# Will this change to a Trainium2 kernel pass its check?

The kernel runs 3 model parts in a row (loftr, citri, dsdec) on the 8 cores of one Trainium2 chip. It is written with Tile and Bass and kept as a source tree under src/, which a build step joins into one file. The check builds it, runs it in the instruction-level simulator with the race detector on, and compares the outputs with a reference. The source before the change passes.

## The change

~~~diff
--- a/src/citri/conv.py
+++ b/src/citri/conv.py
@@ -1,13 +1,7 @@
 from src.citri.config import CONV_N, FIRST, OWN_IN, OWN_OUT, TAPS
 from src.common.ops import OP, spread
 BANKS = (0, 1, 7)
-def diagonals(k, n, b):
-    k.nc.vector.wait_ge(k.act, n.act)
-    k.nc.vector.wait_ge(k.pool, 2)
-    for j in range(TAPS):
-        k.nc.vector.tensor_scalar(k.a.diag[:, b, j, :], k.a.ident[:], k.a.vc2[:, j * 8 + b:j * 8 + b + 1], None, OP.mult).then_inc(k.dve, 1)
-    return n._replace(dve=n.dve + TAPS)
-def diagonals_on_pool(k, n, blocks, act):
+def diagonals(k, n, blocks, act):
     k.nc.gpsimd.wait_ge(k.act, act)
     for b in blocks:
         taps = k.a.vc2[:, 0:88].rearrange("p (j b) -> p j b", b=8)[:, :, b]
@@ -16,17 +10,15 @@
     return n._replace(pool=n.pool + len(blocks))
 def edges(k, n):
     nc, a = k.nc, k.a
-    nc.gpsimd.wait_ge(k.act, n.act)
-    nc.gpsimd.wait_ge(k.dve, n.dve)
+    for engine, sem, first, m, e in ((nc.vector, k.dve, 128, 5, 2), (nc.gpsimd, k.pool, 122, 6, 3)):
+        engine.wait_ge(k.act, n.act)
+        engine.wait_ge(k.dve, n.dve)
+        engine.tensor_scalar(a.y0c[:, :, first:first + m], a.y0c[:, :, first:first + m], a.edge[:, e:e + 1], None, OP.mult).then_inc(sem, 1)
     at = 0
     for first, m in (*OWN_IN, (150, 32)):
         nc.gpsimd.tensor_copy(a.y0o[:, :, at:at + m], a.y0c[:, :, first:first + m]).then_inc(k.pool, 1)
         at += m
-    nc.vector.wait_ge(k.act, n.act)
-    nc.vector.wait_ge(k.dve, n.dve)
-    for first, m, e in ((128, 5, 2), (122, 6, 3)):
-        nc.vector.tensor_scalar(a.y0c[:, :, first:first + m], a.y0c[:, :, first:first + m], a.edge[:, e:e + 1], None, OP.mult).then_inc(k.dve, 1)
-    return n._replace(dve=n.dve + 2, pool=n.pool + 3)
+    return n._replace(dve=n.dve + 1, pool=n.pool + 4)
 def run(k, n):
     nc, a = k.nc, k.a
     for b in range(8):
--- a/src/citri/load.py
+++ b/src/citri/load.py
@@ -1,5 +1,5 @@
 from src.common import consts, stream
-WUP, WDOWN, WSQ, WEX = 6, (10, 11, 14, 15), 12, 13
+WUP, WDOWN, WSQ, WEX = 4, (8, 9, 12, 13), 10, 11
 PIECES = ((0, 6), (6, 8), (8, 12), (12, 16))
 def second(k, start, counts):
     a, ins = k.a, k.ins
@@ -13,7 +13,8 @@
     consts.rows(k.nc.gpsimd, k.small[2], k.a.vr2b, [k.ins["citri_" + v] for v in ("g_a0", "b_a0", "b_up0", "b_down0", "b_sq0", "b_ex0", "ls0")])
 def taps(k, n):
     k.nc.tensor.wait_ge(k.small[1], 16)
-    return consts.turn(k, n, k.a.vr2, 88, 6, k.a.vc2[:, 0:88])
+    k.nc.tensor.wait_ge(k.act, n.act)
+    return consts.turn(k, n, k.a.vr2, 88, 0, k.a.vc2[:, 0:88])
 def columns(k, n):
     k.nc.tensor.wait_ge(k.small[2], 112)
     n = consts.turn(k, n, k.a.vr2b, 57, 2, k.a.vc2[:, 88:145])
--- a/src/citri/norm.py
+++ b/src/citri/norm.py
@@ -1,6 +1,6 @@
 from src.citri import conv
 from src.citri.config import VEC
-from src.common import norms
+from src.common import consts, norms
 def run(k, n, pe):
     nc, a = k.nc, k.a
     for i, (engine, copy, sem) in enumerate(((nc.scalar, nc.scalar.copy, k.act), (nc.vector, nc.vector.tensor_copy, k.dve), (nc.scalar, nc.scalar.copy, k.act))):
@@ -8,13 +8,16 @@
         for src, b, c, m in conv.parts(a, i):
             copy(a.ub[:, b, c], src).then_inc(sem, 1)
     n = n._replace(act=n.act + 4, dve=n.dve + 2)
+    consts.warm(k, 2, 8)
     nc.tensor.wait_ge(k.act, n.act)
     nc.tensor.wait_ge(k.dve, n.dve)
     n = norms.mean(k, n, a.ones10[:], 2, 128, [a.ub[:, b, :] for b in range(8)], a.mu2[:])
+    consts.warm(k, 6, 24)
     spans = (slice(0, 3), slice(3, 6), slice(6, 8))
     n = norms.center(k, n, [(src, a.c2[:, b, c], a.mu2[:, c], m) for i in range(3) for src, b, c, m in conv.parts(a, i)],
                      [(a.c2[:, s, :], a.c2q[:, s, :], 2 * i + 2) for i, s in enumerate(spans)])
     n = norms.deviation(k, n, a.ones10[:], 3, 128, [(a.c2q[:, b, :], n.act - 2 + b // 3) for b in range(8)], a.eps[:, 1:2], a.rs3[:])
+    consts.warm(k, 6, 18)
     g, s = VEC["g_a"], VEC["b_a"]
     return norms.scale(k, n, a.c2, a.rs3[:], a.h3, ((0, 1, 2, 3), (4, 5, 6, 7)), a.vc2[:, g:g + 8], a.vc2[:, s:s + 8])
 
--- a/src/common/arena.py
+++ b/src/common/arena.py
@@ -12,8 +12,8 @@
     return out, base
 CONST = [
     ("ident", [128, 128], BF), ("ones5", [128, 128], BF), ("ones10", [128, 128], BF), ("ones11", [128, 128], BF),
-    ("onesrow", [1, 512], BF), ("edge", [128, 4], F32), ("eps", [128, 2], F32), ("brow", [1, 4, 512], BF),
-    ("vr1", [36, 128], BF), ("vc1", [128, 36], F32), ("vr2", [88, 128], BF), ("vr2b", [57, 128], BF), ("vc2", [128, 145], F32),
+    ("e0", [128, 182], BF), ("edge", [128, 4], F32), ("eps", [128, 2], F32), ("brow", [128, 4, 512], BF),
+    ("vr1", [8, 128], BF), ("vr1b", [20, 128], BF), ("vc1", [128, 28], F32), ("vr2", [88, 128], BF), ("vr2b", [57, 128], BF), ("vc2", [128, 145], F32),
     ("vr3", [32, 128], BF), ("vc3", [128, 32], F32), ("turn", [64, 64], BF), ("gc", [6, 512], BF), ("cs", [64, 2], F32), ("csb", [64, 2], BF),
 ]
 ACT1 = [
--- a/src/common/consts.py
+++ b/src/common/consts.py
@@ -4,16 +4,23 @@
 from src.loftr.config import ROWS
 def fixed(k, n):
     nc, a = k.nc, k.a
-    for t, v in ((a.ones5[:], 1 / 512), (a.onesrow[:], 1.0), (a.eps[:, 0:1], 1e-5), (a.eps[:, 1:2], 1e-6), (a.ones10[:], 1 / 1024), (a.ones11[:], 1 / 2048)):
+    for t, v in ((a.ones5[:], 1 / 512), (a.brow[:], 0.0), (a.e0[:], 0.0)):
+        nc.vector.memset(t, v).then_inc(k.dve, 1)
+    nc.vector.wait_ge(k.dve, n.dve + 3)
+    for t, v in ((a.e0[0:1, :], 1.0), (a.eps[:, 0:1], 1e-5), (a.eps[:, 1:2], 1e-6)):
         nc.vector.memset(t, v).then_inc(k.dve, 1)
     nc.gpsimd.memset(a.ident[:], 0.0).then_inc(k.pool, 1)
     nc.gpsimd.wait_ge(k.pool, n.pool + 1)
     nc.gpsimd.affine_select(out=a.ident[:], in_=a.ident[:], compare_op=OP.not_equal, fill=1.0, base=0, pattern=[[-1, 128]], channel_multiplier=1).then_inc(k.pool, 1)
     return n._replace(dve=n.dve + 6, pool=n.pool + 2)
-def warm(k, count):
+def means(k, n):
+    for t, v in ((k.a.ones10[:], 1 / 1024), (k.a.ones11[:], 1 / 2048)):
+        k.nc.vector.memset(t, v).then_inc(k.dve, 1)
+    return n._replace(dve=n.dve + 2)
+def warm(k, bank, count):
     for i in range(count):
-        k.nc.tensor.matmul(k.a.f32(3)[:, 0:128], k.a.ones5[:], k.a.ones5[:], start=True, stop=True)
-def edges(k, pid):
+        k.nc.tensor.matmul(k.a.f32(bank)[:, 0:128], k.a.ones5[:], k.a.ones5[:], start=True, stop=True)
+def edges(k, engine, pid):
     table = np.ones((8, 128, 4), np.float32)
     own = np.zeros(256, np.float32)
     for first, count, before, after in ROWS:
@@ -22,7 +29,7 @@
     table[0, :, 2] = 0
     table[7, :, 3] = 0
     masks = k.nc.inline_tensor(table, name="masks")
-    k.nc.scalar.dma_start(out=k.a.edge[:], in_=masks[bass.ds(pid, 1), :, :].rearrange("o p f -> (o p) f")).then_inc(k.small[4], 16)
+    engine.dma_start(out=k.a.edge[:], in_=masks[bass.ds(pid, 1), :, :].rearrange("o p f -> (o p) f")).then_inc(k.small[4], 16)
 def rows(engine, sem, tile, vectors):
     at = 0
     for v in vectors:
--- a/src/common/kernel.py
+++ b/src/common/kernel.py
@@ -9,7 +9,7 @@
         self.a = Arena(tc.nc)
         self.pe, self.act, self.dve, self.pool = (tc.alloc_semaphore(f"at_{n}") for n in Counts._fields)
         self.ring = [tc.alloc_semaphore(f"ring{i}") for i in range(RING)]
-        self.small = [tc.alloc_semaphore(f"small{i}") for i in range(8)]
+        self.small = [tc.alloc_semaphore(f"small{i}") for i in range(11)]
         self.fin = [tc.alloc_semaphore(f"fin{i}") for i in range(9)]
         self.mark = [tc.alloc_semaphore(f"mark{i}") for i in range(8)]
 def close(k, n, fin):
--- a/src/dsdec/load.py
+++ b/src/dsdec/load.py
@@ -1,6 +1,6 @@
 from src.common import consts
 from src.common.ops import OP
-WQ, WKV, WUK, LAT, ROT, WGATE, WUV, WO, WUP, WDOWN = 16, 17, 18, 19, 22, 23, 24, 28, 29, 30
+WQ, WKV, WUK, LAT, ROT, WGATE, WUV, WO, WUP, WDOWN = 14, 15, 16, 17, 20, 21, 22, 26, 27, 28
 def vectors(k):
     a, ins, pool = k.a, k.ins, k.nc.gpsimd
     consts.rows(pool, k.small[3], a.vr3, [ins["dsdec_g_a"], ins["dsdec_g_m"]])
--- a/src/loftr/kv.py
+++ b/src/loftr/kv.py
@@ -1,41 +1,36 @@
-from src.common import stream
 from src.common.ops import AF, OP
 from src.loftr.config import TILES
-from src.loftr.load import WK, WV
-def project(k, n):
+KEYS, VALUES = (2, 3), (6, 7)
+def project(k, n, t, h):
     nc, a = k.nc, k.a
-    nc.tensor.wait_ge(k.dve, 2)
-    for i, (w, load, row, bank) in enumerate(((a.wk, WK, 0, 2), (a.wv, WV, 1, 4))):
-        for t, (first, m) in enumerate(TILES):
-            out = a.f32(bank + t)[:m, :]
-            nc.tensor.matmul(out, a.onesrow[0:1, 0:m], a.brow[0:1, row, :], start=True, stop=False)
-            if i == t == 0:
-                nc.tensor.wait_ge(k.act, n.act)
-                nc.tensor.wait_ge(k.dve, n.dve)
-            if t == 0:
-                stream.wait(nc.tensor, k, load)
-            for b in range(4):
-                ins = nc.tensor.matmul(out, a.hT[:, b, first:first + m], w[:, b, :], start=False, stop=b == 3)
-            ins.then_inc(k.pe, 1)
-    return n._replace(pe=n.pe + 4)
-def activate(k, n):
+    first, m = TILES[t]
+    for i, (w, sem, bank) in enumerate(((a.wk, k.small[8], KEYS[t]), (a.wv, k.small[9], VALUES[t]))):
+        out = a.f32(bank)[:m, :]
+        nc.tensor.wait_ge(sem, 32)
+        nc.tensor.matmul(out, a.e0[:, 0:m], a.brow[:, i, :], start=True, stop=False)
+        for b in range(4):
+            if i == 0:
+                nc.tensor.wait_ge(*((k.act, h.act - (5, 1)[t] + b) if b < 2 else (k.dve, h.dve - (4, 1)[t] + b - 2)))
+            ins = nc.tensor.matmul(out, a.hT[:, b, first:first + m], w[:, b, :], start=False, stop=b == 3)
+        ins.then_inc(k.pe, 1)
+    return n._replace(pe=n.pe + 2)
+def activate(k, n, pe):
     nc, a = k.nc, k.a
     nc.vector.wait_ge(k.small[4], 16)
     nc.scalar.wait_ge(k.small[4], 16)
     for t, (first, m) in enumerate(TILES):
         nc.vector.tensor_copy(a.vv[:m, t, :, 64:65], a.edge[:m, t:t + 1].unsqueeze(1).broadcast_to([m, 4, 1])).then_inc(k.dve, 1)
     for t, (first, m) in enumerate(TILES):
-        nc.vector.wait_ge(k.pe, n.pe - 3 + t)
-        nc.vector.tensor_scalar(a.neg[:m, t, :], a.f32(2 + t)[:m, :], 0.0, None, OP.min).then_inc(k.dve, 1)
-    for t, (first, m) in enumerate(TILES):
-        p = a.f32(2 + t)[:m, :]
-        nc.scalar.wait_ge(k.dve, n.dve + 3 + t)
+        p = a.f32(KEYS[t])[:m, :]
+        nc.vector.wait_ge(k.pe, pe[t] - 1)
+        nc.vector.tensor_scalar(a.neg[:m, t, :], p, 0.0, None, OP.min).then_inc(k.dve, 1)
+        nc.scalar.wait_ge(k.dve, n.dve + 2 * t + 3)
         nc.scalar.activation(out=a.ek[:m, t, :], in_=a.neg[:m, t, :], func=AF.Exp).then_inc(k.act, 1)
         nc.vector.wait_ge(k.act, n.act + 3 * t + 1)
         nc.vector.scalar_tensor_tensor(a.kk[:m, t, :], p, 0.0, a.ek[:m, t, :], OP.max, OP.add).then_inc(k.dve, 1)
-        v = a.f32(4 + t)[:m, :].rearrange("p (g c) -> p g c", g=4)
+        v = a.f32(VALUES[t])[:m, :].rearrange("p (g c) -> p g c", g=4)
         mask = a.edge[:m, t:t + 1]
-        nc.scalar.wait_ge(k.pe, n.pe - 1 + t)
+        nc.scalar.wait_ge(k.pe, pe[t])
         nc.scalar.activation(out=a.vv[:m, t, :, 0:64], in_=v[:, :, 0:64], func=AF.Copy, scale=mask).then_inc(k.act, 1)
         nc.scalar.activation(out=a.vv[:m, t, :, 65:129], in_=v[:, :, 64:128], func=AF.Copy, scale=mask).then_inc(k.act, 1)
     return n._replace(act=n.act + 6, dve=n.dve + 6)
--- a/src/loftr/load.py
+++ b/src/loftr/load.py
@@ -1,29 +1,31 @@
 import concourse.bass as bass
 from src.common import consts, stream
-WK, WV, WQ, WO, WMUP, WMDOWN = range(6)
-def weights(k, names):
+WQ, WO, WMUP, WMDOWN = range(4)
+def weights(k, *names):
     tiles = dict(w_k=k.a.wk, w_v=k.a.wv, w_q=k.a.wq, w_o=k.a.wo, w_mup=k.a.wmup, w_mdown=k.a.wmdown)
     return [(tiles[name][:], k.ins["loftr_" + name].rearrange("(b p) c -> p b c", p=128), ()) for name in names]
 def start(k):
-    a, ins = k.a, k.ins
-    x, pid = ins["loftr_x"], k.nc.scalar.partition_id()
+    a, ins, sp, act = k.a, k.ins, k.nc.sync, k.nc.scalar
+    x, pid = ins["loftr_x"], sp.partition_id()
+    def bias(engine, sem, i, name):
+        engine.dma_start(out=a.brow[0:1, i, :], in_=ins["loftr_" + name].rearrange("(o c) -> o c", o=1)).then_inc(sem, 16)
     for at, tile, first, n in ((pid * 116 + 90, 0, 0, 128), ((pid * 12 + 91) % 96, 1, 0, 5), (pid * 12, 1, 5, 17), (pid * 32 + 1024, 1, 22, 32)):
-        k.nc.scalar.dma_start(out=a.x[first:first + n, tile, :], in_=x[bass.ds(at, n), :]).then_inc(k.small[5 + tile], 16)
-    consts.edges(k, pid)
-    sp, sem = k.nc.sync, k.small[0]
-    def bias(i, name):
-        sp.dma_start(out=a.brow[0:1, i, :], in_=ins["loftr_" + name].rearrange("(o c) -> o c", o=1)).then_inc(sem, 16)
-    stream.run(k, WK, weights(k, ["w_k"]))
-    consts.rows(sp, sem, a.vr1, [ins["loftr_g_a"], ins["loftr_b_a"]])
-    bias(0, "b_k")
-    bias(1, "b_v")
-    stream.run(k, WV, weights(k, ["w_v"]))
-    bias(2, "b_q")
-    consts.rows(sp, sem, a.vr1[8:], [ins["loftr_" + v] for v in ("g_m", "b_m", "b_mup", "b_mdown")])
-    bias(3, "b_o")
-    stream.run(k, WQ, weights(k, ["w_q", "w_o", "w_mup", "w_mdown"]))
+        sp.dma_start(out=a.x[first:first + n, tile, :], in_=x[bass.ds(at, n), :]).then_inc(k.small[5 + tile], 16)
+    consts.edges(k, sp, pid)
+    consts.rows(act, k.small[0], a.vr1, [ins["loftr_g_a"], ins["loftr_b_a"]])
+    act.wait_ge(k.dve, 2)
+    for i, (sem, w, b) in enumerate(((k.small[8], "w_k", "b_k"), (k.small[9], "w_v", "b_v"))):
+        ((out, src, _),) = weights(k, w)
+        act.dma_start(out=out, in_=src).then_inc(sem, 16)
+        bias(act, sem, i, b)
+    act.preload_act_table_set("natural_log_exp_and_others")
+    sp.wait_ge(k.dve, 2)
+    bias(sp, k.small[7], 2, "b_q")
+    bias(sp, k.small[7], 3, "b_o")
+    stream.run(k, WQ, weights(k, "w_q"))
+    consts.rows(sp, k.small[7], a.vr1b, [ins["loftr_" + v] for v in ("g_m", "b_m", "b_mup", "b_mdown")])
+    stream.run(k, WO, weights(k, "w_o", "w_mup", "w_mdown"))
 def columns(k, n):
-    k.nc.tensor.wait_ge(k.small[0], 160)
-    k.nc.tensor.wait_ge(k.pool, 2)
-    return consts.turn(k, n, k.a.vr1, 28, 7, k.a.vc1[:, 0:28])
+    k.nc.tensor.wait_ge(k.small[7], 96)
+    return consts.turn(k, n, k.a.vr1b, 20, 6, k.a.vc1[:, 8:28])
 
--- a/src/loftr/mlp.py
+++ b/src/loftr/mlp.py
@@ -1,4 +1,4 @@
-from src.common import norms, stream
+from src.common import consts, norms, stream
 from src.common.ops import AF, OP
 from src.loftr.config import NP, VEC
 from src.loftr.load import WMDOWN, WMUP
@@ -10,12 +10,15 @@
     nc.scalar.wait_ge(k.pe, n.pe)
     nc.scalar.copy(a.x1b[:, 2:4, :], half[1]).then_inc(k.act, 1)
     n = n._replace(act=n.act + 1, dve=n.dve + 1)
+    consts.warm(k, 1, 6)
     nc.tensor.wait_ge(k.act, n.act)
     nc.tensor.wait_ge(k.dve, n.dve)
     n = norms.mean(k, n, a.ones5[:], 7, NP, [a.x1b[:, b, :] for b in range(4)], a.mu1[:])
+    consts.warm(k, 1, 16)
     n = norms.center(k, n, [(half[h], a.c1[:, 2 * h:2 * h + 2, :], a.mu1[:], 2) for h in range(2)],
                      [(a.c1[:, 2 * h:2 * h + 2, :], a.c1q[:, 2 * h:2 * h + 2, :], h + 1) for h in range(2)])
     n = norms.deviation(k, n, a.ones5[:], 0, NP, [(a.c1q[:, b, :], n.act - 1 + b // 2) for b in range(4)], a.eps[:, 0:1], a.rs2[:])
+    consts.warm(k, 1, 16)
     return norms.scale(k, n, a.c1, a.rs2[:], a.h2, ((0, 1), (2, 3)), a.vc1[:, VEC["g_m"]:VEC["g_m"] + 4], a.vc1[:, VEC["b_m"]:VEC["b_m"] + 4])
 def up(k, n):
     nc, a = k.nc, k.a
@@ -35,6 +38,7 @@
 def down(k, n):
     nc, a = k.nc, k.a
     stream.wait(nc.tensor, k, WMDOWN)
+    nc.scalar.preload_act_table_set("natural_log_exp_and_others")
     for o in range(4):
         at = (o % 2) * NP
         out = a.f32(5 + o // 2)[:, at:at + NP]
--- a/src/loftr/norm.py
+++ b/src/loftr/norm.py
@@ -1,33 +1,51 @@
+from src.common import consts
 from src.common.ops import AF, OP
-from src.loftr.config import NP, TILES, VEC
+from src.loftr.config import TILES, VEC
 def run(k, n):
     nc, a = k.nc, k.a
-    for t, (first, m) in enumerate(TILES):
+    g, s = VEC["g_a"], VEC["b_a"]
+    def stats(t, m):
+        at = n.dve + 3 * t
         nc.vector.wait_ge(k.small[5 + t], (16, 48)[t])
         nc.vector.bn_stats(out=a.st1[:m, t, :], in_=a.x[:m, t, :]).then_inc(k.dve, 1)
-        nc.vector.wait_ge(k.dve, n.dve + 2 * t + 1)
+        nc.vector.wait_ge(k.dve, at + 1)
         nc.vector.bn_aggr(out=a.mv1[:m, t, :], in_=a.st1[:m, t, :]).then_inc(k.dve, 1)
-    for t, (first, m) in enumerate(TILES):
-        nc.scalar.wait_ge(k.dve, n.dve + 2 * t + 2)
+        nc.scalar.wait_ge(k.dve, at + 2)
         nc.scalar.activation(out=a.rs1[:m, t:t + 1], in_=a.mv1[:m, t, 1:2], func=AF.Ln, bias=a.eps[:m, 0:1]).then_inc(k.act, 1)
-        nc.scalar.wait_ge(k.act, n.act + 2 * t + 1)
+        nc.scalar.wait_ge(k.act, n.act + 5 * t + 1)
         nc.scalar.activation(out=a.rs1[:m, t:t + 1], in_=a.rs1[:m, t:t + 1], func=AF.Exp, scale=-0.5).then_inc(k.act, 1)
-        nc.vector.wait_ge(k.act, n.act + 2 * t + 2)
+    def rows(t, m):
+        nc.vector.wait_ge(k.act, n.act + 5 * t + 2)
         nc.vector.tensor_scalar(a.xh[:m, t, :], a.x[:m, t, :], a.mv1[:m, t, 0:1], a.rs1[:m, t:t + 1], OP.subtract, OP.mult).then_inc(k.dve, 1)
-        nc.tensor.wait_ge(k.dve, n.dve + 5 + t)
+        nc.tensor.wait_ge(k.dve, n.dve + 5 * t + 3)
         for b in range(4):
-            at = (b % 2) * NP + first
-            ins = nc.tensor.transpose(a.bf(b // 2)[:, at:at + m], a.xh[:m, t, b * 128:b * 128 + 128], a.ident[:m, :m])
+            ins = nc.tensor.transpose(a.bf(4 * t + b // 2)[:, b % 2 * 128:b % 2 * 128 + m], a.xh[:m, t, b * 128:b * 128 + 128], a.ident[:m, :m])
         ins.then_inc(k.pe, 1)
-    g, s = VEC["g_a"], VEC["b_a"]
+    def blocks(t, first, m, half):
+        for b in (2 * half, 2 * half + 1):
+            src = a.bf(4 * t + half)[:, b % 2 * 128:b % 2 * 128 + m]
+            out, gain, bias = a.hT[:, b, first:first + m], a.vc1[:, g + b:g + b + 1], a.vc1[:, s + b:s + b + 1]
+            if half == 0:
+                nc.scalar.activation(out=out, in_=src, func=AF.Identity, scale=gain, bias=bias).then_inc(k.act, 1)
+            else:
+                nc.vector.tensor_scalar(out, src, gain, bias, OP.mult, OP.add).then_inc(k.dve, 1)
+    (f0, m0), (f1, m1) = TILES
+    stats(0, m0)
+    nc.tensor.wait_ge(k.small[0], 32)
+    nc.tensor.wait_ge(k.pool, 2)
+    consts.turn(k, n, a.vr1, 8, 7, a.vc1[:, 0:8])
+    rows(0, m0)
     nc.scalar.wait_ge(k.pe, n.pe + 2)
+    nc.scalar.wait_ge(k.act, n.act + 3)
+    blocks(0, f0, m0, 0)
+    stats(1, m1)
     nc.vector.wait_ge(k.pe, n.pe + 2)
-    nc.vector.wait_ge(k.act, n.act)
-    for b in range(4):
-        src = a.bf(b // 2)[:, (b % 2) * NP:(b % 2) * NP + NP]
-        if b < 2:
-            nc.scalar.activation(out=a.hT[:, b, :], in_=src, func=AF.Identity, scale=a.vc1[:, g + b:g + b + 1], bias=a.vc1[:, s + b:s + b + 1]).then_inc(k.act, 1)
-        else:
-            nc.vector.tensor_scalar(a.hT[:, b, :], src, a.vc1[:, g + b:g + b + 1], a.vc1[:, s + b:s + b + 1], OP.mult, OP.add).then_inc(k.dve, 1)
-    return n._replace(pe=n.pe + 2, act=n.act + 6, dve=n.dve + 8)
+    nc.vector.wait_ge(k.act, n.act + 3)
+    blocks(0, f0, m0, 1)
+    rows(1, m1)
+    nc.scalar.wait_ge(k.pe, n.pe + 3)
+    blocks(1, f1, m1, 0)
+    nc.vector.wait_ge(k.pe, n.pe + 3)
+    blocks(1, f1, m1, 1)
+    return n._replace(pe=n.pe + 3, act=n.act + 9, dve=n.dve + 10)
 
--- a/src/loftr/oproj.py
+++ b/src/loftr/oproj.py
@@ -10,7 +10,7 @@
         c = slice(b * 128, b * 128 + 128)
         for t, (first, m) in enumerate(TILES):
             add(b, a.x[:m, t, c], a.ident[:m, :m], start=b % 2 == 0 and t == 0, cols=slice(first, first + m))
-        add(b, a.brow[0:1, 3, c], a.onesrow[0:1, 0:NP])
+        add(b, a.brow[:, 3, c], a.e0[:])
     stream.wait(nc.tensor, k, WO)
     for h in range(2):
         nc.tensor.wait_ge(k.dve, n.dve - 1 + h)
--- a/src/loftr/query.py
+++ b/src/loftr/query.py
@@ -5,22 +5,23 @@
 def project(k, n):
     nc, a = k.nc, k.a
     stream.wait(nc.tensor, k, WQ)
+    nc.tensor.wait_ge(k.small[7], 96)
     for h in range(2):
         for b in (2 * h, 2 * h + 1):
-            out = a.f32(6 + h)[:, (b % 2) * NP:(b % 2) * NP + NP]
-            nc.tensor.matmul(out, a.brow[0:1, 2, b * 128:b * 128 + 128], a.onesrow[0:1, 0:NP], start=True, stop=False)
+            out = a.f32(4 + h)[:, (b % 2) * NP:(b % 2) * NP + NP]
+            nc.tensor.matmul(out, a.brow[:, 2, b * 128:b * 128 + 128], a.e0[:], start=True, stop=False)
             for i in range(4):
                 ins = nc.tensor.matmul(out, a.wq[:, i, b * 128:b * 128 + 128], a.hT[:, i, :], start=False, stop=i == 3)
         ins.then_inc(k.pe, 1)
     for h in range(2):
         nc.vector.wait_ge(k.pe, n.pe + h + 1)
-        nc.vector.tensor_scalar(a.neg[:, h, 0:2 * NP], a.f32(6 + h)[:, 0:2 * NP], 0.0, None, OP.min).then_inc(k.dve, 1)
+        nc.vector.tensor_scalar(a.neg[:, h, 0:2 * NP], a.f32(4 + h)[:, 0:2 * NP], 0.0, None, OP.min).then_inc(k.dve, 1)
     for h in range(2):
         ek = a.ek[:, h, 0:2 * NP]
         nc.scalar.wait_ge(k.dve, n.dve + h + 1)
         nc.scalar.activation(out=ek, in_=a.neg[:, h, 0:2 * NP], func=AF.Exp).then_inc(k.act, 1)
         nc.vector.wait_ge(k.act, n.act + h + 1)
-        nc.vector.scalar_tensor_tensor(a.qT[:, 2 * h:2 * h + 2, :].rearrange("p b c -> p (b c)"), a.f32(6 + h)[:, 0:2 * NP], 0.0, ek, OP.max, OP.add).then_inc(k.dve, 1)
+        nc.vector.scalar_tensor_tensor(a.qT[:, 2 * h:2 * h + 2, :].rearrange("p b c -> p (b c)"), a.f32(4 + h)[:, 0:2 * NP], 0.0, ek, OP.max, OP.add).then_inc(k.dve, 1)
     return n._replace(pe=n.pe + 2, act=n.act + 2, dve=n.dve + 4)
 def mix(k, n):
     nc, a = k.nc, k.a
--- a/src/schedule.py
+++ b/src/schedule.py
@@ -15,36 +15,34 @@
     done |= {(k.mark[m], value): k.a.pick(name, "") for m, value, name in ready}
     return k.tc.tile_critical(name=f"section{i}", done=done)
 def first(k):
-    with section(k, 0, "01234567", "ident ones5 ones10 ones11 onesrow eps edge x vr1 brow vc1 xh st1 mv1 rs1 hT neg ek kk vv qT sn sd wk wv wq wo wmup wmdown "
+    with section(k, 0, "01234567", "ident ones5 ones10 ones11 e0 eps edge x vr1 vr1b brow vc1 xh st1 mv1 rs1 hT neg ek kk vv qT sn sd wk wv wq wo wmup wmdown "
                  "vr2 vr2b vc2 gl diag vr3 gc csb", (0, 4, "ssend")):
         load.start(k)
-        k.nc.scalar.preload_act_table_set("natural_log_exp_and_others")
         n = consts.fixed(k, START)
         k.nc.tensor.wait_ge(k.dve, 1)
-        consts.warm(k, 36)
+        consts.warm(k, 3, 60)
         load2.vectors(k)
         load3.vectors(k)
-        n = load.columns(k, n)
+        n = h = norm.run(k, n)
+        n = t0 = kv.project(k, n, 0, h)
         n = taps = load2.taps(k, n)
-        n = norm.run(k, n)
-        n = kv.project(k, n)
-        n = conv.diagonals(k, n, 1)
-        n = kv.activate(k, n)
+        n = t1 = kv.project(k, n, 1, h)
+        n = kv.activate(k, n, (t0.pe, t1.pe))
         n = kv.state(k, n, k.mark[0])
         n = query.project(k, n)
         n = load2.columns(k, n)
-        n = conv.diagonals(k, n, 2)
+        n = load.columns(k, n)
+        n = consts.means(k, n)
         n = state.blank(k, n)
-        n = conv.diagonals_on_pool(k, n, (0,), taps.act)
-        k.nc.tensor.wait_ge(k.dve, n.dve - 11)
-        consts.warm(k, 24)
+        n = conv.diagonals(k, n, (0, 1), taps.act)
+        consts.warm(k, 3, 24)
         close(k, n, k.fin[0])
     return n
 def second(k, n):
-    with section(k, 1, "01234567", "ident onesrow eps edge sall sn sd qT neg mixT x brow wo x1b mu1 c1 c1q rs2 h2 vc1 vc2 diag wmup hid1 wmdown wup wdown wsq wex y0c y0o ones5 "
+    with section(k, 1, "01234567", "ident e0 ones5 eps edge sall sn sd qT neg mixT x brow wo x1b mu1 c1 c1q rs2 h2 vc1 vc2 diag wmup hid1 wmdown wup wdown wsq wex y0c y0o "
                  "vr3 vc3 csb cs turn"):
         n = load3.columns(k, n)
-        n = conv.diagonals_on_pool(k, n, (3, 4, 5, 6), 0)
+        n = conv.diagonals(k, n, range(2, 8), 0)
         n = t = state.total(k, n)
         n = query.mix(k, n)
         q = n
@@ -52,14 +50,13 @@
         n = mlp.norm(k, n)
         n = u = mlp.up(k, n)
         n = load3.turn(k, n)
-        n = conv.diagonals(k, n, 7)
         n = mlp.down(k, n)
         stream.run(k, load2.WUP, load2.second(k, t.pe, (q.pe, o.pe, u.pe, n.pe)))
         n = conv.edges(k, n)
         close(k, n, k.fin[1])
     return n
 def third(k, n):
-    with section(k, 2, "01234567", "ident eps diag y0c y0o y0r ub mu2 ones10 c2 c2q rs3 h3 vc2 wup hid2 wdown yT ysum ysb wsq wq3 wkv wuk wukT lat latT qs qpad",
+    with section(k, 2, "01234567", "ident eps diag y0c y0o y0r ub mu2 ones10 c2 c2q rs3 h3 vc2 wup hid2 wdown yT ysum ysb wsq wq3 wkv wuk wukT lat latT qs qpad ones5",
                  (1, 3, "e2s")):
         n = c = conv.run(k, n)
         n = t = out.turn(k, n)
@@ -97,7 +94,7 @@
         stream.run(k, load3.WUV, load3.fifth(k, (k.dve, p.dve)))
         k.nc.tensor.wait_ge(k.act, p.act)
         k.nc.tensor.wait_ge(k.dve, p.dve)
-        n = latent.run(k, n, k.small[7])
+        n = latent.run(k, n, k.small[10])
         at = []
         for t in range(2):
             for s in (1, 0):
@@ -113,7 +110,7 @@
             n = w = attend.weights(k, n, t, shifted[t])
             n = d = softmax.divide(k, n, k.a.P[:, t, :], k.a.smx[:, t, :], w.act)
             n = attend.turn(k, n, t, d.dve)
-        n = attend.context(k, n, k.small[7])
+        n = attend.context(k, n, k.small[10])
         n = attend.mix(k, n, k.mark[4])
         close(k, n, k.fin[4])
     return n, here
~~~

## Review

The change renumbers weight loads, moves biases to full-width matmuls, adds warm matmuls and splits the first norm. In what order do the sections of src/schedule.py call the loads, norms, projections and diagonals, and what names does each section hold?

~~~text
$ cat -n src/schedule.py | sed -n '1,75p'
1	from src.citri import conv, ffn, gate
2	from src.citri import load as load2
3	from src.citri import norm as norm2
4	from src.citri import out as out2
5	from src.common import consts, exchange, softmax, stream
6	from src.common.kernel import CLOSERS, START, close
7	from src.dsdec import attend, cache, final, latent
8	from src.dsdec import ffn as ffn3
9	from src.dsdec import load as load3
10	from src.dsdec import query as query3
11	from src.dsdec.config import SCALE
12	from src.loftr import kv, load, mlp, norm, oproj, out, query, state
13	def section(k, i, banks, names, *ready):
14	    done = {(k.fin[i], CLOSERS): k.a.pick(names, banks)}
15	    done |= {(k.mark[m], value): k.a.pick(name, "") for m, value, name in ready}
16	    return k.tc.tile_critical(name=f"section{i}", done=done)
17	def first(k):
18	    with section(k, 0, "01234567", "ident ones5 ones10 ones11 onesrow eps edge x vr1 brow vc1 xh st1 mv1 rs1 hT neg ek kk vv qT sn sd wk wv wq wo wmup wmdown "
19	                 "vr2 vr2b vc2 gl diag vr3 gc csb", (0, 4, "ssend")):
20	        load.start(k)
21	        k.nc.scalar.preload_act_table_set("natural_log_exp_and_others")
22	        n = consts.fixed(k, START)
23	        k.nc.tensor.wait_ge(k.dve, 1)
24	        consts.warm(k, 36)
25	        load2.vectors(k)
26	        load3.vectors(k)
27	        n = load.columns(k, n)
28	        n = taps = load2.taps(k, n)
29	        n = norm.run(k, n)
30	        n = kv.project(k, n)
31	        n = conv.diagonals(k, n, 1)
32	        n = kv.activate(k, n)
33	        n = kv.state(k, n, k.mark[0])
34	        n = query.project(k, n)
35	        n = load2.columns(k, n)
36	        n = conv.diagonals(k, n, 2)
37	        n = state.blank(k, n)
38	        n = conv.diagonals_on_pool(k, n, (0,), taps.act)
39	        k.nc.tensor.wait_ge(k.dve, n.dve - 11)
40	        consts.warm(k, 24)
41	        close(k, n, k.fin[0])
42	    return n
43	def second(k, n):
44	    with section(k, 1, "01234567", "ident onesrow eps edge sall sn sd qT neg mixT x brow wo x1b mu1 c1 c1q rs2 h2 vc1 vc2 diag wmup hid1 wmdown wup wdown wsq wex y0c y0o ones5 "
45	                 "vr3 vc3 csb cs turn"):
46	        n = load3.columns(k, n)
47	        n = conv.diagonals_on_pool(k, n, (3, 4, 5, 6), 0)
48	        n = t = state.total(k, n)
49	        n = query.mix(k, n)
50	        q = n
51	        n = o = oproj.run(k, n)
52	        n = mlp.norm(k, n)
53	        n = u = mlp.up(k, n)
54	        n = load3.turn(k, n)
55	        n = conv.diagonals(k, n, 7)
56	        n = mlp.down(k, n)
57	        stream.run(k, load2.WUP, load2.second(k, t.pe, (q.pe, o.pe, u.pe, n.pe)))
58	        n = conv.edges(k, n)
59	        close(k, n, k.fin[1])
60	    return n
61	def third(k, n):
62	    with section(k, 2, "01234567", "ident eps diag y0c y0o y0r ub mu2 ones10 c2 c2q rs3 h3 vc2 wup hid2 wdown yT ysum ysb wsq wq3 wkv wuk wukT lat latT qs qpad",
63	                 (1, 3, "e2s")):
64	        n = c = conv.run(k, n)
65	        n = t = out.turn(k, n)
66	        n = norm2.run(k, n, c.pe)
67	        n = load3.blank(k, n)
68	        n = ffn.up(k, n)
69	        stream.run(k, load3.WQ, load3.early(k))
70	        n = out.copy(k, n, t.pe)
71	        n = ffn.down(k, n)
72	        n = gate.squeeze(k, n, k.mark[1])
73	        n = cache.keys(k, n)
74	        n = cache.latents(k, n, 0, ((3, 5, 7), (4, 6, 1)), ((k.act, n.act), (k.dve, n.dve)))
75	        close(k, n, k.fin[2])
~~~

The change touches src/common/consts.py, where fixed, warm, edges, rows and turn live. How does turn allocate its bank, wait and count, and which engine copies its result?

~~~text
$ cat -n src/common/consts.py | sed -n '1,37p'
1	import concourse.bass as bass
2	import numpy as np
3	from src.common.ops import AF, OP
4	from src.loftr.config import ROWS
5	def fixed(k, n):
6	    nc, a = k.nc, k.a
7	    for t, v in ((a.ones5[:], 1 / 512), (a.onesrow[:], 1.0), (a.eps[:, 0:1], 1e-5), (a.eps[:, 1:2], 1e-6), (a.ones10[:], 1 / 1024), (a.ones11[:], 1 / 2048)):
8	        nc.vector.memset(t, v).then_inc(k.dve, 1)
9	    nc.gpsimd.memset(a.ident[:], 0.0).then_inc(k.pool, 1)
10	    nc.gpsimd.wait_ge(k.pool, n.pool + 1)
11	    nc.gpsimd.affine_select(out=a.ident[:], in_=a.ident[:], compare_op=OP.not_equal, fill=1.0, base=0, pattern=[[-1, 128]], channel_multiplier=1).then_inc(k.pool, 1)
12	    return n._replace(dve=n.dve + 6, pool=n.pool + 2)
13	def warm(k, count):
14	    for i in range(count):
15	        k.nc.tensor.matmul(k.a.f32(3)[:, 0:128], k.a.ones5[:], k.a.ones5[:], start=True, stop=True)
16	def edges(k, pid):
17	    table = np.ones((8, 128, 4), np.float32)
18	    own = np.zeros(256, np.float32)
19	    for first, count, before, after in ROWS:
20	        own[first + before:first + count - after] = 1
21	    table[:, :, 0], table[:, :, 1] = own[:128], own[128:]
22	    table[0, :, 2] = 0
23	    table[7, :, 3] = 0
24	    masks = k.nc.inline_tensor(table, name="masks")
25	    k.nc.scalar.dma_start(out=k.a.edge[:], in_=masks[bass.ds(pid, 1), :, :].rearrange("o p f -> (o p) f")).then_inc(k.small[4], 16)
26	def rows(engine, sem, tile, vectors):
27	    at = 0
28	    for v in vectors:
29	        flat = v.rearrange("(r c) -> r c", c=128) if len(v.shape) == 1 else v.rearrange("j (b c) -> (j b) c", c=128)
30	        engine.dma_start(out=tile[at:at + flat.shape[0], :], in_=flat).then_inc(sem, 16)
31	        at += flat.shape[0]
32	def turn(k, n, rows, count, bank, out):
33	    nc, a = k.nc, k.a
34	    nc.tensor.transpose(a.bf(bank)[:, 0:count], rows[0:count, :], a.ident[0:count, 0:count]).then_inc(k.pe, 1)
35	    nc.scalar.wait_ge(k.pe, n.pe + 1)
36	    nc.scalar.activation(out=out, in_=a.bf(bank)[:, 0:count], func=AF.Copy).then_inc(k.act, 1)
37	    return n._replace(pe=n.pe + 1, act=n.act + 1)
~~~

The change renumbers the loads. How does src/common/stream.py map a load number to a ring semaphore and a threshold?

~~~text
$ cat -n src/common/stream.py | sed -n '1,11p'
1	from src.common.kernel import RING
2	def run(k, first, loads):
3	    sp = k.nc.sync
4	    for i, (out, src, credits) in enumerate(loads, first):
5	        if i >= RING:
6	            sp.wait_ge(k.ring[i % RING], 16 * (i // RING))
7	        for sem, value in credits:
8	            sp.wait_ge(sem, value)
9	        sp.dma_start(out=out, in_=src).then_inc(k.ring[i % RING], 16)
10	def wait(engine, k, i):
11	    engine.wait_ge(k.ring[i % RING], 16 * (i // RING + 1))
~~~

Hazards to settle: warm and turn banks 0, 1, 2, 3, 6, 7 overwriting unread values; the dropped wait on n.dve - 11; pool edges; moved counts; renumbered ring loads; small[7]; brow and e0 fills; table preloads. The diff shows conv's BANKS 0, 1, 7, and that edges scales columns 128 to 132 and 122 to 127. What are OWN_IN, TILES, NP, RING, CLOSERS, START and the other constants in upper case over src?

~~~text
$ grep -rnE '^(OWN|CONV|FIRST|TAPS|TILES|NP|ROWS|VEC|RING|CLOSERS|START|Counts|AF|OP|BF|CAST|[A-Z_, ]+ =)' src
src/citri/config.py:1:TAPS, CH, HID = 11, 1024, 2048
src/citri/config.py:2:OWN_IN, OWN_OUT = ((6, 116), (133, 12)), ((0, 116), (127, 12))
src/citri/config.py:3:FIRST = 1
src/citri/config.py:4:CONV_N = 139
src/citri/config.py:5:NEXT = slice(117, 128, 2)
src/citri/config.py:6:VEC = dict(taps=0, g_a=88, b_a=96, b_up=104, b_down=120, b_sq=128, b_ex=129, ls=137)
src/citri/conv.py:3:BANKS = (0, 1, 7)
src/citri/load.py:2:WUP, WDOWN, WSQ, WEX = 6, (10, 11, 14, 15), 12, 13
src/citri/load.py:3:PIECES = ((0, 6), (6, 8), (8, 12), (12, 16))
src/main.py:3:CORES = ("core_a", "core_b", "hbm")
src/common/arena.py:2:BASE, END = 16640, 229344
src/common/arena.py:3:BANKS = 8
src/common/arena.py:13:CONST = [
src/common/arena.py:26:KEEP = [("y0c", [128, 4, 182], BF), ("y0o", [128, 4, 160], BF), ("y0r", [128, 2, 512], BF)]
src/common/arena.py:51:DIAG = [("diag", [128, 8, 11, 128], BF)]
src/common/arena.py:52:DIAGB = [("latT", [128, 6, 4, 513], BF)]
src/common/arena.py:53:OWN = [("wq3", [128, 16, 384], BF), ("wsq", [128, 8, 128], BF), ("wex", [128, 1024], BF), ("lat", [128, 6, 4, 512], BF), ("rot", [128, 6, 4, 64], BF),
src/common/arena.py:55:LATE = [("wdown3", [128, 24, 256], BF)]
src/common/ops.py:2:BF, F32 = mybir.dt.bfloat16, mybir.dt.float32
src/common/ops.py:3:AF = mybir.ActivationFunctionType
src/common/ops.py:4:OP = mybir.AluOpType
src/common/ops.py:5:AX = mybir.AxisListType
src/common/exchange.py:4:CHIP_ARMS = 128
src/common/exchange.py:5:EVERY = [list(range(8))]
src/common/exchange.py:11:GATHER = dict(repeat="R p f -> S p R f")
src/common/kernel.py:3:Counts = namedtuple("Counts", "pe act dve pool")
src/common/kernel.py:4:START = Counts(0, 0, 0, 0)
src/common/kernel.py:5:RING = 8
src/common/kernel.py:20:CLOSERS = 4
src/loftr/config.py:1:D, HEADS, HD, HID = 512, 8, 64, 1024
src/loftr/config.py:2:EPS, EPS_MIX = 1e-5, 1e-6
src/loftr/config.py:3:ROWS = ((0, 128, 6, 6), (128, 22, 5, 5), (150, 32, 0, 0))
src/loftr/config.py:4:NP = 182
src/loftr/config.py:5:TILES = ((0, 128), (128, 54))
src/loftr/config.py:6:VEC = dict(g_a=0, b_a=4, g_m=8, b_m=12, b_mup=16, b_mdown=24)
src/loftr/load.py:3:WK, WV, WQ, WO, WMUP, WMDOWN = range(6)
src/build.py:13:SRC = Path(__file__).resolve().parent
src/build.py:14:NAME = (SRC / "NAME").read_text().strip()
src/build.py:15:FUNCS = (ast.FunctionDef, ast.AsyncFunctionDef, ast.Lambda)
src/build.py:16:COMPS = (ast.ListComp, ast.SetComp, ast.DictComp, ast.GeneratorExp)
(49 lines in all)
~~~

Own columns are 6 to 121, 133 to 144 and 150 to 181, so they are disjoint from the masked 122 to 132; RING is 8. What order and credits do the loads in src/citri/load.py have, given that their numbers drop by two, and which semaphore does each vector load meet?

~~~text
$ cat -n src/citri/load.py | sed -n '1,22p'
1	from src.common import consts, stream
2	WUP, WDOWN, WSQ, WEX = 6, (10, 11, 14, 15), 12, 13
3	PIECES = ((0, 6), (6, 8), (8, 12), (12, 16))
4	def second(k, start, counts):
5	    a, ins = k.a, k.ins
6	    up, down = (ins[f"citri_w_{v}0"].rearrange("(b p) c -> p b c", p=128) for v in ("up", "down"))
7	    ups = [(a.wup[:, 2 * i:2 * i + 2, :], up[:, 2 * i:2 * i + 2, :], ((k.pe, start),)) for i in range(4)]
8	    downs = [(a.wdown[:, lo:hi, :], down[:, lo:hi, :], ((k.pe, at),)) for (lo, hi), at in zip(PIECES, counts)]
9	    squeeze = [(a.wsq[:], ins["citri_w_sq0"].rearrange("(b p) c -> p b c", p=128), ()), (a.wex[:], ins["citri_w_ex0"][:, :], ())]
10	    return ups + downs[:2] + squeeze + downs[2:]
11	def vectors(k):
12	    consts.rows(k.nc.gpsimd, k.small[1], k.a.vr2, [k.ins["citri_taps0"]])
13	    consts.rows(k.nc.gpsimd, k.small[2], k.a.vr2b, [k.ins["citri_" + v] for v in ("g_a0", "b_a0", "b_up0", "b_down0", "b_sq0", "b_ex0", "ls0")])
14	def taps(k, n):
15	    k.nc.tensor.wait_ge(k.small[1], 16)
16	    return consts.turn(k, n, k.a.vr2, 88, 6, k.a.vc2[:, 0:88])
17	def columns(k, n):
18	    k.nc.tensor.wait_ge(k.small[2], 112)
19	    n = consts.turn(k, n, k.a.vr2b, 57, 2, k.a.vc2[:, 88:145])
20	    k.nc.scalar.wait_ge(k.act, n.act)
21	    k.nc.scalar.mul(k.a.gl[:, 0, :], k.a.vc2[:, 137:145], 0.5).then_inc(k.act, 1)
22	    return n._replace(act=n.act + 1)
~~~

The loads of src/dsdec/load.py are renumbered as well by the change. In what order are they streamed, from which number, and do the constants 14 to 28 match the count of pieces in each list?

~~~text
$ cat -n src/dsdec/load.py | sed -n '1,53p'
1	from src.common import consts
2	from src.common.ops import OP
3	WQ, WKV, WUK, LAT, ROT, WGATE, WUV, WO, WUP, WDOWN = 16, 17, 18, 19, 22, 23, 24, 28, 29, 30
4	def vectors(k):
5	    a, ins, pool = k.a, k.ins, k.nc.gpsimd
6	    consts.rows(pool, k.small[3], a.vr3, [ins["dsdec_g_a"], ins["dsdec_g_m"]])
7	    pool.dma_start(out=a.gc[:], in_=ins["dsdec_g_c"].rearrange("(o c) -> o c", o=1).broadcast_to([6, 512])).then_inc(k.small[3], 16)
8	    for i, name in enumerate(("dsdec_cos", "dsdec_sin")):
9	        for h in range(2):
10	            pool.dma_start(out=a.csb[32 * h:32 * h + 32, i:i + 1], in_=ins[name].rearrange("o c -> c o")).then_inc(k.small[3], 16)
11	def columns(k, n):
12	    k.nc.tensor.wait_ge(k.small[3], 112)
13	    return consts.turn(k, n, k.a.vr3, 32, 7, k.a.vc3[:])
14	def turn(k, n):
15	    nc, a = k.nc, k.a
16	    nc.gpsimd.memset(a.turn[:], 0.0).then_inc(k.pool, 1)
17	    for i, (base, fill) in enumerate(((-32, 1.0), (32, -1.0))):
18	        nc.gpsimd.wait_ge(k.pool, n.pool + i + 1)
19	        nc.gpsimd.affine_select(out=a.turn[:], in_=a.turn[:], compare_op=OP.not_equal, fill=fill, base=base, pattern=[[1, 64]], channel_multiplier=-1).then_inc(k.pool, 1)
20	    nc.vector.wait_ge(k.small[3], 112)
21	    nc.vector.tensor_copy(a.cs[:], a.csb[:]).then_inc(k.dve, 1)
22	    nc.vector.wait_ge(k.dve, n.dve + 1)
23	    nc.vector.wait_ge(k.pool, n.pool + 3)
24	    nc.vector.tensor_scalar(a.turn[:], a.turn[:], a.cs[:, 1:2], None, OP.mult).then_inc(k.dve, 1)
25	    nc.vector.wait_ge(k.dve, n.dve + 2)
26	    nc.vector.scalar_tensor_tensor(a.turn[:], a.ident[0:64, 0:64], a.cs[:, 0:1], a.turn[:], OP.mult, OP.add).then_inc(k.dve, 1)
27	    return n._replace(dve=n.dve + 3, pool=n.pool + 3)
28	def blank(k, n):
29	    k.nc.gpsimd.memset(k.a.qs[:], 0.0).then_inc(k.pool, 1)
30	    k.nc.gpsimd.memset(k.a.qpad[:], 0.0).then_inc(k.pool, 1)
31	    return n._replace(pool=n.pool + 2)
32	def pads(k, n):
33	    for t in (k.a.wgate, k.a.wupg):
34	        k.nc.gpsimd.memset(t[:, :, 352:384], 0.0).then_inc(k.pool, 1)
35	    return n._replace(pool=n.pool + 2)
36	def early(k):
37	    a, ins = k.a, k.ins
38	    return [(a.wq3[:], ins["dsdec_w_q"].rearrange("(b p) c -> p b c", p=128), ()), (a.wkv[:], ins["dsdec_w_kv"].rearrange("(b p) c -> p b c", p=128), ()),
39	            (a.wuk[:], ins["dsdec_w_uk"].rearrange("(b p) h e -> p b h e", p=128), ()), cache(k, 0), cache(k, 2)]
40	def cache(k, b, *credits):
41	    return k.a.lat[:, b:b + 2], k.ins["dsdec_lat_past"].rearrange("b (p j) c -> p b j c", p=128)[:, b:b + 2], credits
42	def columns_of(k, tile, name, *credits):
43	    return tile[:, :, 0:352], k.ins["dsdec_w_" + name].rearrange("(b p) c -> p b c", p=128), credits
44	def fourth(k, *credits):
45	    return [cache(k, 4, *credits), (k.a.rot[:], k.ins["dsdec_rot_past"].rearrange("b (p j) c -> p b j c", p=128), ()), columns_of(k, k.a.wgate, "gate")]
46	def fifth(k, *credits):
47	    uv = k.ins["dsdec_w_uv"].rearrange("(b p) (g h) e -> p b g (h e)", p=128, g=4)
48	    return [*((k.a.wuv[:, b, :].rearrange("p (g c) -> p g c", g=4), uv[:, b], credits) for b in range(4)),
49	            (k.a.wo3[:], k.ins["dsdec_w_o"].rearrange("(b p) c -> p b c", p=128), ()), columns_of(k, k.a.wupg, "up")]
50	def down(k, *credits):
51	    w = k.ins["dsdec_w_down"].rearrange("(r i) c -> i r c", r=8)
52	    t = k.a.wdown3[:].rearrange("p (r o) c -> p r o c", o=3)
53	    return [(t[:, :, o, :], w[128 * o:128 * o + 128], credits) for o in range(2)] + [(t[0:96, :, 2, :], w[256:352], ())]
~~~

The lists give loads 4 to 13, 14 to 18, 19 to 21, 22 to 27 and 28 to 30 after the change, matching the new constants. What banks and counts does kv.state use after activate, and does it cover banks 0, 3 and 6?

~~~text
$ cat -n src/loftr/kv.py | sed -n '21,57p'
21	def activate(k, n):
22	    nc, a = k.nc, k.a
23	    nc.vector.wait_ge(k.small[4], 16)
24	    nc.scalar.wait_ge(k.small[4], 16)
25	    for t, (first, m) in enumerate(TILES):
26	        nc.vector.tensor_copy(a.vv[:m, t, :, 64:65], a.edge[:m, t:t + 1].unsqueeze(1).broadcast_to([m, 4, 1])).then_inc(k.dve, 1)
27	    for t, (first, m) in enumerate(TILES):
28	        nc.vector.wait_ge(k.pe, n.pe - 3 + t)
29	        nc.vector.tensor_scalar(a.neg[:m, t, :], a.f32(2 + t)[:m, :], 0.0, None, OP.min).then_inc(k.dve, 1)
30	    for t, (first, m) in enumerate(TILES):
31	        p = a.f32(2 + t)[:m, :]
32	        nc.scalar.wait_ge(k.dve, n.dve + 3 + t)
33	        nc.scalar.activation(out=a.ek[:m, t, :], in_=a.neg[:m, t, :], func=AF.Exp).then_inc(k.act, 1)
34	        nc.vector.wait_ge(k.act, n.act + 3 * t + 1)
35	        nc.vector.scalar_tensor_tensor(a.kk[:m, t, :], p, 0.0, a.ek[:m, t, :], OP.max, OP.add).then_inc(k.dve, 1)
36	        v = a.f32(4 + t)[:m, :].rearrange("p (g c) -> p g c", g=4)
37	        mask = a.edge[:m, t:t + 1]
38	        nc.scalar.wait_ge(k.pe, n.pe - 1 + t)
39	        nc.scalar.activation(out=a.vv[:m, t, :, 0:64], in_=v[:, :, 0:64], func=AF.Copy, scale=mask).then_inc(k.act, 1)
40	        nc.scalar.activation(out=a.vv[:m, t, :, 65:129], in_=v[:, :, 64:128], func=AF.Copy, scale=mask).then_inc(k.act, 1)
41	    return n._replace(act=n.act + 6, dve=n.dve + 6)
42	def state(k, n, mark):
43	    nc, a = k.nc, k.a
44	    nc.tensor.wait_ge(k.dve, n.dve)
45	    nc.tensor.wait_ge(k.act, n.act)
46	    for h in range(2):
47	        for g in (2 * h, 2 * h + 1):
48	            out = a.f32(h)[:, (g % 2) * 129:(g % 2) * 129 + 129]
49	            for t, (first, m) in enumerate(TILES):
50	                ins = nc.tensor.matmul(out, a.kk[:m, t, g * 128:g * 128 + 128], a.vv[:m, t, g, :], start=t == 0, stop=t == 1)
51	        ins.then_inc(k.pe, 1)
52	        p = a.f32(h)[:, 0:258].rearrange("p (g c) -> p g c", g=2)
53	        nc.scalar.wait_ge(k.pe, n.pe + h + 1)
54	        nc.scalar.activation(out=a.ssend[0:64, 2 * h:2 * h + 2, :], in_=p[0:64, :, 0:65], func=AF.Copy).then_inc(mark, 1)
55	        nc.vector.wait_ge(k.pe, n.pe + h + 1)
56	        nc.vector.tensor_copy(a.ssend[64:128, 2 * h:2 * h + 2, :], p[64:128, :, 64:129]).then_inc(mark, 1)
57	    return n._replace(pe=n.pe + 2)
~~~

kv.state waits for every count of activate before it writes banks 0 and 1. The query projection moves to banks 4 and 5 and loses no printed wait. Which waits and banks do project and mix have in full?

~~~text
$ cat -n src/loftr/query.py | sed -n '1,43p'
1	from src.common import stream
2	from src.common.ops import AF, OP
3	from src.loftr.config import NP
4	from src.loftr.load import WQ
5	def project(k, n):
6	    nc, a = k.nc, k.a
7	    stream.wait(nc.tensor, k, WQ)
8	    for h in range(2):
9	        for b in (2 * h, 2 * h + 1):
10	            out = a.f32(6 + h)[:, (b % 2) * NP:(b % 2) * NP + NP]
11	            nc.tensor.matmul(out, a.brow[0:1, 2, b * 128:b * 128 + 128], a.onesrow[0:1, 0:NP], start=True, stop=False)
12	            for i in range(4):
13	                ins = nc.tensor.matmul(out, a.wq[:, i, b * 128:b * 128 + 128], a.hT[:, i, :], start=False, stop=i == 3)
14	        ins.then_inc(k.pe, 1)
15	    for h in range(2):
16	        nc.vector.wait_ge(k.pe, n.pe + h + 1)
17	        nc.vector.tensor_scalar(a.neg[:, h, 0:2 * NP], a.f32(6 + h)[:, 0:2 * NP], 0.0, None, OP.min).then_inc(k.dve, 1)
18	    for h in range(2):
19	        ek = a.ek[:, h, 0:2 * NP]
20	        nc.scalar.wait_ge(k.dve, n.dve + h + 1)
21	        nc.scalar.activation(out=ek, in_=a.neg[:, h, 0:2 * NP], func=AF.Exp).then_inc(k.act, 1)
22	        nc.vector.wait_ge(k.act, n.act + h + 1)
23	        nc.vector.scalar_tensor_tensor(a.qT[:, 2 * h:2 * h + 2, :].rearrange("p b c -> p (b c)"), a.f32(6 + h)[:, 0:2 * NP], 0.0, ek, OP.max, OP.add).then_inc(k.dve, 1)
24	    return n._replace(pe=n.pe + 2, act=n.act + 2, dve=n.dve + 4)
25	def mix(k, n):
26	    nc, a = k.nc, k.a
27	    for h in range(2):
28	        for i, (w, bank) in enumerate(((a.sd, 3), (a.sn, 1))):
29	            if h == 0:
30	                nc.tensor.wait_ge(k.act, n.act - 1 + i)
31	                nc.tensor.wait_ge(k.dve, n.dve - 1 + i)
32	            for g in (2 * h, 2 * h + 1):
33	                ins = nc.tensor.matmul(a.f32(bank + h)[:, (g % 2) * NP:(g % 2) * NP + NP], w[:, g, :], a.qT[:, g, :], start=True, stop=True)
34	            ins.then_inc(k.pe, 1)
35	        den = a.neg[:, h, 0:2 * NP]
36	        nc.scalar.wait_ge(k.pe, n.pe + 2 * h + 1)
37	        nc.scalar.activation(out=den, in_=a.f32(3 + h)[:, 0:2 * NP], func=AF.Ln, bias=a.eps[:, 1:2]).then_inc(k.act, 1)
38	        nc.scalar.wait_ge(k.act, n.act + 2 * h + 1)
39	        nc.scalar.activation(out=den, in_=den, func=AF.Exp, scale=-1.0).then_inc(k.act, 1)
40	        nc.vector.wait_ge(k.pe, n.pe + 2 * h + 2)
41	        nc.vector.wait_ge(k.act, n.act + 2 * h + 2)
42	        nc.vector.tensor_tensor(a.mixT[:, 2 * h:2 * h + 2, :].rearrange("p b c -> p (b c)"), a.f32(1 + h)[:, 0:2 * NP], den, OP.mult).then_inc(k.dve, 1)
43	    return n._replace(pe=n.pe + 4, act=n.act + 4, dve=n.dve + 2)
~~~

The warm matmuls of citri norm write banks 2 and 6, while out.copy waits on the earlier t.pe. Line 12 of schedule.py imports out from src.loftr, so that is the turn and copy of section 2. Which banks do loftr out.turn and out.copy use?

~~~text
$ cat -n src/loftr/out.py | sed -n '1,22p'
1	from src.common import exchange
2	from src.common.ops import AF
3	def turn(k, n):
4	    nc, a = k.nc, k.a
5	    for t, m in ((0, 128), (1, 32)):
6	        for b in range(4):
7	            ins = nc.tensor.transpose(a.bf(4 + t)[:m, b * 128:b * 128 + 128], a.y0o[:, b, t * 128:t * 128 + m], a.ident[:])
8	        ins.then_inc(k.pe, 1)
9	    return n._replace(pe=n.pe + 2)
10	def copy(k, n, pe):
11	    for t, m in ((0, 128), (1, 32)):
12	        k.nc.vector.wait_ge(k.pe, pe - 1 + t)
13	        k.nc.vector.tensor_copy(k.a.y0r[:m, t, :], k.a.bf(4 + t)[:m, 0:512]).then_inc(k.dve, 1)
14	    return n._replace(dve=n.dve + 2)
15	def send(k):
16	    every = k.nc.dram_tensor("y0_every", [1280, 512], k.a.y0r.dtype)
17	    places = [[(every[96 + 116 * r:212 + 116 * r, :], k.a.y0r[0:116, 0, :]), (every[12 * r:12 * r + 12, :], k.a.y0r[116:128, 0, :]),
18	               (every[1024 + 32 * r:1056 + 32 * r, :], k.a.y0r[0:32, 1, :])] for r in range(8)]
19	    for dst, src in places[0]:
20	        k.nc.sync.dma_start(out=dst, in_=src)
21	    exchange.to_rank0(k.tc, "y0", places, every[:, :])
22	    return every
~~~

loftr out.turn and out.copy use banks 4 and 5, so bank 6 of the warm matmuls has no reader there. In section 1 mlp.norm warms bank 1, which query.mix had written and vector had read at line 42. Does oproj make the tensor engine wait for that vector read before it?

~~~text
$ cat -n src/loftr/oproj.py | sed -n '1,22p'
1	from src.common import stream
2	from src.loftr.config import NP, TILES
3	from src.loftr.load import WO
4	def run(k, n):
5	    nc, a = k.nc, k.a
6	    def add(b, w, x, start=False, stop=False, cols=slice(0, NP)):
7	        at = (b % 2) * NP
8	        return nc.tensor.matmul(a.f32(5 + b // 2)[:, at + cols.start:at + cols.stop], w, x, start=start, stop=stop, skip_group_check=True)
9	    for b in range(4):
10	        c = slice(b * 128, b * 128 + 128)
11	        for t, (first, m) in enumerate(TILES):
12	            add(b, a.x[:m, t, c], a.ident[:m, :m], start=b % 2 == 0 and t == 0, cols=slice(first, first + m))
13	        add(b, a.brow[0:1, 3, c], a.onesrow[0:1, 0:NP])
14	    stream.wait(nc.tensor, k, WO)
15	    for h in range(2):
16	        nc.tensor.wait_ge(k.dve, n.dve - 1 + h)
17	        for b in range(4):
18	            for i in (2 * h, 2 * h + 1):
19	                ins = add(b, a.wo[:, i, b * 128:b * 128 + 128], a.mixT[:, i, :], stop=i == 3)
20	            if h and b % 2:
21	                ins.then_inc(k.pe, 1)
22	    return n._replace(pe=n.pe + 2)
~~~

oproj line 16 waits for both vector products of mix, so bank 1 is free before the warm matmuls. The change moves partition_id and the dynamic x slices from the scalar to the sync engine. Where does src use partition_id?

~~~text
$ grep -rnE 'partition_id|gpsimd\.tensor|pool\.tensor|nc\.sync|scalar\.dma_start' src
src/citri/gate.py:7:    nc.gpsimd.tensor_copy(a.e2s[:, 48:72].rearrange("p (b c) -> p b c", b=4), a.y0o[:, :, NEXT]).then_inc(mark, 1)
src/citri/gate.py:9:    nc.gpsimd.tensor_copy(a.e2s[:, 0:48].rearrange("p (b c) -> p b c", b=8), a.yT[:, :, NEXT]).then_inc(mark, 1)
src/citri/conv.py:23:        nc.gpsimd.tensor_copy(a.y0o[:, :, at:at + m], a.y0c[:, :, first:first + m]).then_inc(k.pool, 1)
src/citri/out.py:21:        k.nc.sync.dma_start(out=dst, in_=src)
src/schedule.py:151:    k.nc.sync.dma_start(out=k.outs[2][:, :], in_=k.a.y2r[:])
src/common/stream.py:3:    sp = k.nc.sync
src/common/consts.py:25:    k.nc.scalar.dma_start(out=k.a.edge[:], in_=masks[bass.ds(pid, 1), :, :].rearrange("o p f -> (o p) f")).then_inc(k.small[4], 16)
src/common/exchange.py:32:    store = k.nc.sync.dma_start(out=out[:, :], in_=every[:, :], cond=k.nc.sync.partition_id() == 0, max_dma_last_dim=2048)
src/loftr/load.py:9:    x, pid = ins["loftr_x"], k.nc.scalar.partition_id()
src/loftr/load.py:11:        k.nc.scalar.dma_start(out=a.x[first:first + n, tile, :], in_=x[bass.ds(at, n), :]).then_inc(k.small[5 + tile], 16)
src/loftr/load.py:13:    sp, sem = k.nc.sync, k.small[0]
src/loftr/out.py:20:        k.nc.sync.dma_start(out=dst, in_=src)
src/dsdec/latent.py:14:    nc.scalar.dma_start(out=a.lat0[:], in_=a.latn[:, 0:512]).then_inc(sent, 16)
~~~

sync already calls partition_id at exchange line 32. Open: refusal of the preload in mlp.down and of dynamic slices on sync. Does the changed kernel pass the check?

## Verdict

1. The change splits loftr norm per tile, moves banks, loads biases into zero-filled brow, adds warm matmuls and moves diagonals and a mask to the pool.
2. Norm counts close: act +9, dve +10, pe +3. In kv.project tile 0 waits act +4, +5 and dve +6, +7; tile 1 waits +8, +9 and +9, +10, the matching hT blocks.
3. Bank 0 (taps) follows tile 0's act wait and its own n.act. kv.state lines 44 and 45 wait for all of activate, freeing banks 2, 3, 6 and 7; the dropped wait on n.dve - 11 is therefore not needed for bank 3.
4. Bank 1 in mlp.norm follows oproj line 16, which waits for mix's vector reads. In citri norm, conv uses 0, 1, 7 and out 4, 5, so warm banks 2 and 6 are free.
5. brow DMAs wait for dve 2; e0 (dve 3, 4) precedes the tensor engine's wait for tile 0's rows, dve 9.
6. edges: copied columns 6-121, 133-144, 150-181 miss masked 122-132; both engines wait for act and dve.
7. Loads 4-13, 14-18, 19-21, 22-27, 28-30 match the constants; pairs eight apart keep their order. small[7] reaches 96 = 2*16 + 4*16; latent moves to small[10].
8. Open, weighed as likely harmless: the preload in mlp.down and dynamic slices on sync, which exchange line 32 partly supports.

Forecast: passes.

## The check

~~~text
tile_stack_loftr_citri_dsdec.py: 34 modules, 1348 lines
Relative error of output 0 in the simulator: 2.847e-03
Relative error of output 1 in the simulator: 3.361e-03
Relative error of output 2 in the simulator: 4.694e-03
1 passed
~~~

## What the pass rests on

The check printed 1 passed, with relative errors up to 4.694e-03. The zero fill of brow by vector and the bias loads from two queues now write the same row 0. Which lines of src/loftr/load.py order those loads after the fill?

~~~text
$ cat -n src/loftr/load.py | sed -n '1,31p'
1	import concourse.bass as bass
2	from src.common import consts, stream
3	WQ, WO, WMUP, WMDOWN = range(4)
4	def weights(k, *names):
5	    tiles = dict(w_k=k.a.wk, w_v=k.a.wv, w_q=k.a.wq, w_o=k.a.wo, w_mup=k.a.wmup, w_mdown=k.a.wmdown)
6	    return [(tiles[name][:], k.ins["loftr_" + name].rearrange("(b p) c -> p b c", p=128), ()) for name in names]
7	def start(k):
8	    a, ins, sp, act = k.a, k.ins, k.nc.sync, k.nc.scalar
9	    x, pid = ins["loftr_x"], sp.partition_id()
10	    def bias(engine, sem, i, name):
11	        engine.dma_start(out=a.brow[0:1, i, :], in_=ins["loftr_" + name].rearrange("(o c) -> o c", o=1)).then_inc(sem, 16)
12	    for at, tile, first, n in ((pid * 116 + 90, 0, 0, 128), ((pid * 12 + 91) % 96, 1, 0, 5), (pid * 12, 1, 5, 17), (pid * 32 + 1024, 1, 22, 32)):
13	        sp.dma_start(out=a.x[first:first + n, tile, :], in_=x[bass.ds(at, n), :]).then_inc(k.small[5 + tile], 16)
14	    consts.edges(k, sp, pid)
15	    consts.rows(act, k.small[0], a.vr1, [ins["loftr_g_a"], ins["loftr_b_a"]])
16	    act.wait_ge(k.dve, 2)
17	    for i, (sem, w, b) in enumerate(((k.small[8], "w_k", "b_k"), (k.small[9], "w_v", "b_v"))):
18	        ((out, src, _),) = weights(k, w)
19	        act.dma_start(out=out, in_=src).then_inc(sem, 16)
20	        bias(act, sem, i, b)
21	    act.preload_act_table_set("natural_log_exp_and_others")
22	    sp.wait_ge(k.dve, 2)
23	    bias(sp, k.small[7], 2, "b_q")
24	    bias(sp, k.small[7], 3, "b_o")
25	    stream.run(k, WQ, weights(k, "w_q"))
26	    consts.rows(sp, k.small[7], a.vr1b, [ins["loftr_" + v] for v in ("g_m", "b_m", "b_mup", "b_mdown")])
27	    stream.run(k, WO, weights(k, "w_o", "w_mup", "w_mdown"))
28	def columns(k, n):
29	    k.nc.tensor.wait_ge(k.small[7], 96)
30	    return consts.turn(k, n, k.a.vr1b, 20, 6, k.a.vc1[:, 8:28])
~~~

Line 16 holds the bias loads on the scalar queue until vector's second increment, and line 22 does the same on the sync queue. In consts.fixed as changed, the zero fill of brow is the second vector memset. With line 16 alone taken away, does the race detector report the fill against the load of b_k or b_v?

Line 16 of src/loftr/load.py makes the scalar queue wait for the second vector increment, the zero fill of the whole of brow, before the loads of b_k and b_v write row 0. The tensor engine waits later for both the load and the fill, which orders its reads but not the two writes. Without the line, a vector write and a DMA write to the same bytes are unordered, so the kernel should fail with a data race on brow; if the fill landed last, the biases of the key and value projections would be zero.

~~~diff
--- a/src/loftr/load.py
+++ b/src/loftr/load.py
@@ -13,7 +13,6 @@
         sp.dma_start(out=a.x[first:first + n, tile, :], in_=x[bass.ds(at, n), :]).then_inc(k.small[5 + tile], 16)
     consts.edges(k, sp, pid)
     consts.rows(act, k.small[0], a.vr1, [ins["loftr_g_a"], ins["loftr_b_a"]])
-    act.wait_ge(k.dve, 2)
     for i, (sem, w, b) in enumerate(((k.small[8], "w_k", "b_k"), (k.small[9], "w_v", "b_v"))):
         ((out, src, _),) = weights(k, w)
         act.dma_start(out=out, in_=src).then_inc(sem, 16)
~~~

The build should succeed and the run likely stops with RaceCondition between the vector memset of brow and a scalar-queue DMA write of brow from line 11, before any output is compared.

~~~text
tile_stack_loftr_citri_dsdec.py: 34 modules, 1347 lines
E   concourse.bass_interp.WorkerRaceCondition: Worker process crashed during simulation: 1 (exit code 1), 2 (exit code 1), 4 (exit code 1), 5 (exit code 1), 6 (exit code 1), 7 (exit code 1), 8 (exit code 1)
E   Worker 1 raised bass_rust.RaceCondition: Single-core race (core 0)
E   WRITE(timed_kernel/brow_101) without proper synchronization with prior op WRITE(timed_kernel/brow_101) which is DVE instruction #2, but this WRITE is only synchronized with DVE instructions through #0. The current op is SDMA packets on HWDGE queue of Activation (qActDynamicHW) engines 0 (#3 on engine 0).
E   Prior Instruction I-247 : DVE Memset out=[dt.uint32@timed_kernel/brow_101_set:[[1024, 128], [1, 1024]]] mode=Const constant=0  update:S[at_dve]++1 layer=timed_kernel
E   Current Instruction I-231 : ACT DMACopy out=[dt.bfloat16@timed_kernel/brow_101_set:[[2048, 1], [1, 512]]] in=[dt.bfloat16@loftr_b_k_set:[[512, 1], [1, 512]]] queue=qActDynamicHW mode=Copy oob_is_err=True cce_op=AluOpType.bypass single_packet=False ant_dge_precooked=True  update:S[small8]+=16 layer=timed_kernel
E   Prior WRITE AP: PhysicalAccessPattern(ap=[[1024, 128], [1, 1024]], offset=0, dtype=dt.uint32, dynamic_ap_info=None, memref='timed_kernel/brow_101', memsetref='timed_kernel/brow_101_set', shape_register=None, bass_ap=None)
E   Current WRITE AP: PhysicalAccessPattern(ap=[[2048, 1], [1, 512]], offset=0, dtype=dt.bfloat16, dynamic_ap_info=None, memref='timed_kernel/brow_101', memsetref='timed_kernel/brow_101_set', shape_register=None, bass_ap=None)
E   Shadow view of prior WRITE:10
E   Shadow view of current WRITE:19
E   Prior Instruction Traceback:
E     File "test_sim_stack_loftr_citri_dsdec.py", line 1161, in test_tile_stack_loftr_citri_dsdec
E       _rtest()
E     File "test_sim_stack_loftr_citri_dsdec.py", line 867, in test_tile_stack_loftr_citri_dsdec
E       _ret = tile_stack_loftr_citri_dsdec_kernel(tc, ins, outs)
E     File "src/main.py:8, in tile_stack_loftr_citri_dsdec_kernel
E       schedule__run(common_kernel__Kernel(tc, ins, outs))
E     File "src/schedule.py:118, in schedule__run
E       n = schedule__first(k)
E     File "src/schedule.py:21, in schedule__first
E       n = common_consts__fixed(k, common_kernel__START)
E     File "src/common/consts.py:8, in common_consts__fixed
E       nc.vector.memset(t, v).then_inc(k.dve, 1)
E   Current Instruction Traceback:
E     File "test_sim_stack_loftr_citri_dsdec.py", line 1161, in test_tile_stack_loftr_citri_dsdec
E       _rtest()
E     File "test_sim_stack_loftr_citri_dsdec.py", line 867, in test_tile_stack_loftr_citri_dsdec
E       _ret = tile_stack_loftr_citri_dsdec_kernel(tc, ins, outs)
E     File "src/main.py:8, in tile_stack_loftr_citri_dsdec_kernel
E       schedule__run(common_kernel__Kernel(tc, ins, outs))
E     File "src/schedule.py:118, in schedule__run
E       n = schedule__first(k)
E     File "src/schedule.py:20, in schedule__first
E       loftr_load__start(k)
E     File "src/loftr/load.py:19, in loftr_load__start
E       bias(act, sem, i, b)
E     File "src/loftr/load.py:11, in bias
E       engine.dma_start(out=a.brow[0:1, i, :], in_=ins["loftr_" + name].rearrange("(o c) -> o c", o=1)).then_inc(sem, 16)
E   caused by RuntimeError: in instruction I-231: OpDebugInfo(OpDebugInfoData { op_name: None, tensorizer_id: None, filename: Some("tile_stack_loftr_citri_dsdec.py"), lineno: Some(945), bass_funcname: Some("loftr_load__start.<locals>.bias"), kernel_name: Some("test_tile_stack_loftr_citri_dsdec:timed_kernel"), 
E   (The other workers' errors are in this exception's `raised`, and on stderr.)
1 failed
~~~

## Why

In the changed kernel, consts.fixed fills brow with zeros as vector's second memset, and the bias loads in src/loftr/load.py write row 0 of the same tile. Line 16 makes the scalar queue wait for at_dve to reach 2 before loading b_k and b_v; line 22 puts the same wait on the sync queue before b_q and b_o. The changed kernel passed. With line 16 alone removed, worker 1 raised RaceCondition between that memset and the b_k load on qActDynamicHW. The runs do not isolate line 22, the moved banks, the renumbered loads or the new counts.

The check passed for the source without a zero fill of brow and for the change with both bias-loading queues waiting for the fill, and failed when the scalar queue loaded its biases without that wait.

Read before the verdict: src/schedule.py:1-75, src/common/consts.py:1-37, src/common/stream.py:1-11, src/citri/load.py:1-22, src/dsdec/load.py:1-53, src/loftr/kv.py:21-57, src/loftr/query.py:1-43, src/loftr/out.py:1-22, src/loftr/oproj.py:1-22.
